# Will this change to a Trainium2 kernel pass its check?

The kernel runs 3 model parts in a row (stable3, qwenmoe, mobilellm) on the 8 cores of one Trainium2 chip. It is written with Tile and Bass and kept as a source tree under src/, which a build step joins into one file. The check builds it, runs it in the instruction-level simulator with the race detector on, and compares the outputs with a reference. The source before the change passes.

## The change

~~~diff
--- a/src/common/kernel.py
+++ b/src/common/kernel.py
@@ -19,6 +19,8 @@
             self.tiles[name] = self.sbuf.tile(list(shape), dtype, name=name, offset=self.arena.at[name])
         return self.touch(self.tiles[name])
     def bank(self, name, shape, dtype, bank):
+        if self.section and bank in self.section.banks:
+            return self.section.view(bank, shape, dtype)
         return self.touch(self.psum.tile(list(shape), dtype, name=name, offset=bank * BANK))
     def evac(self, out, in_, engine=None):
         self.turn += 1
--- a/src/common/matmul.py
+++ b/src/common/matmul.py
@@ -2,7 +2,8 @@
 def accumulate(k, out, pairs, skip=False):
     last = len(pairs) - 1
     for i, (lhsT, rhs) in enumerate(pairs):
-        k.nc.tensor.matmul(out, lhsT, rhs, start=i == 0, stop=i == last, skip_group_check=skip)
+        mm = k.nc.tensor.matmul(out, lhsT, rhs, start=i == 0, stop=i == last, skip_group_check=skip)
+    return mm
 def keep_warm(k, n):
     ps = k.bank("warm_ps", (128, 512), F32, 3)
     for _ in range(n):
--- a/src/common/norms.py
+++ b/src/common/norms.py
@@ -6,9 +6,12 @@
 STEPS = 3
 def use_roots(k):
     k.nc.scalar.preload_act_table_set(TABLES)
-def inverse_root(k, out, total, width):
-    k.nc.scalar.activation(out, total, ACT.Ln, bias=k.buf("eps")[0 : out.shape[0], :], scale=1.0 / width)
-    k.nc.scalar.activation(out, out, ACT.Exp, scale=-0.5)
+def inverse_root(k, s, out, total, width):
+    log = k.nc.scalar.activation(out, total, ACT.Ln, bias=k.buf("eps")[0 : out.shape[0], :], scale=1.0 / width)
+    if s:
+        s.wait("act", s.mark("act", log))
+    root = k.nc.scalar.activation(out, out, ACT.Exp, scale=-0.5)
+    return s and s.mark("act", root)
 def inverse_root_by_steps(k, out, total, width, v, a):
     nc, i32 = k.nc, mybir.dt.int32
     nc.vector.tensor_scalar(v, total, 1.0 / width, EPS, ALU.mult, ALU.add)
--- a/src/common/section.py
+++ b/src/common/section.py
@@ -1,13 +1,22 @@
-from src.common.types import LANES
+from src.common.arena import BANK
+from src.common.types import F32, LANES
 class Section:
-    def __init__(self, k, name):
-        self.k, self.name = k, name
+    def __init__(self, k, name, banks=()):
+        self.k, self.name, self.numbers, self.banks = k, name, banks, {}
         self.counts, self.seen, self.done, self.freed = {}, {}, {}, set()
     def __enter__(self):
         self.k.touched, self.k.section = {}, self
         self.block = self.k.tc.tile_critical(name=self.name, done=self.done)
         self.block.__enter__()
+        self.banks = {n: self.k.touch(self.k.psum.tile([128, 512], F32, name=f"{self.name}{n}", offset=n * BANK)) for n in self.numbers}
         return self
+    def view(self, n, shape, dtype):
+        view, size = self.banks[n][0 : shape[0], :], 1
+        view = view.bitcast(dtype) if dtype != F32 else view
+        for d in shape[1:]:
+            size *= d
+        names = "abcd"[: len(shape) - 1]
+        return view[:, 0:size].rearrange(f"p ({' '.join(names)}) -> p {' '.join(names)}", **dict(zip(names, shape[1:])))
     def mark(self, lane, inst):
         inst.then_inc(self.k.lanes[lane], 1)
         self.counts[lane] = self.counts.get(lane, 0) + 1
--- a/src/common/softmax.py
+++ b/src/common/softmax.py
@@ -1,8 +1,9 @@
 from src.common.types import ACT, ALU, AX
-def softmax(k, e, scores, stat, scale):
+def softmax(k, s, e, scores, stat, scale):
     nc = k.nc
-    nc.vector.tensor_reduce(stat[:, 0:1], scores, AX.X, ALU.max)
-    nc.vector.tensor_scalar(stat[:, 0:1], stat[:, 0:1], -scale, None, ALU.mult)
-    nc.scalar.activation(e, scores, ACT.Exp, bias=stat[:, 0:1], scale=scale, accum_out=stat[:, 1:2])
-    nc.vector.reciprocal(stat[:, 0:1], stat[:, 1:2])
+    s.wait("dve", s.mark("dve", nc.vector.tensor_reduce(stat[:, 0:1], scores, AX.X, ALU.max)))
+    s.wait("act", s.mark("dve", nc.vector.tensor_scalar(stat[:, 0:1], stat[:, 0:1], -scale, None, ALU.mult)))
+    e_done = s.mark("act", nc.scalar.activation(e, scores, ACT.Exp, bias=stat[:, 0:1], scale=scale, accum_out=stat[:, 1:2]))
+    s.wait("dve", e_done)
+    return e_done, s.mark("dve", nc.vector.reciprocal(stat[:, 0:1], stat[:, 1:2]))
 
--- a/src/common/transpose.py
+++ b/src/common/transpose.py
@@ -1,3 +1,3 @@
 def to_columns(k, out, block, rows):
-    k.nc.tensor.transpose(out, block, k.const.ident[0:rows, 0:rows])
+    return k.nc.tensor.transpose(out, block, k.const.ident[0:rows, 0:rows])
 
--- /dev/null
+++ b/src/mobilellm/attention.py
@@ -0,0 +1,19 @@
+import src.mobilellm.mix as mix
+import src.mobilellm.out_proj as out_proj
+import src.mobilellm.qkv as qkv
+import src.mobilellm.scores as scores
+from src.common.section import Section
+from src.common.types import ACT
+def run(k, ps_x):
+    with Section(k, "m_attention", banks=(2, 3, 4, 5, 6, 7)) as s:
+        xg, sq = qkv.norm(k, s, ps_x)
+        blocks = qkv.rotate(k, s, qkv.products(k, s, xg, sq))
+        p = scores.run(k, s, blocks)
+        pT, pnT = mix.transpose(k, s, p)
+        v = qkv.values(k, s)
+        mixT = mix.run(k, s, pT, (pnT, v))
+        out_proj.run(k, s, mixT)
+    k.nc.scalar.preload_act_table(ACT.Silu)
+def send(k, exchange):
+    exchange.send(k.buf("m_z")[:], "R p k b -> S p R k b")
+
--- a/src/mobilellm/mix.py
+++ b/src/mobilellm/mix.py
@@ -2,38 +2,49 @@
 from src.common.types import BF16, F32
 from src.common.views import steps
 from src.mobilellm.config import CHUNKS, E, GROUP, HALF, HEADS, J, KV, ROW, ROWS, S8, SEQS, UNITS
-def transpose(k):
+def transpose(k, s, p_done):
     p, pn, pT, pnT = k.buf("m_p"), k.buf("m_pn"), k.buf("m_pT"), k.buf("m_pnT")
-    ps = k.bank("m_pT_ps", (S8, J, ROWS), BF16, 5)
-    for j in range(J):
-        to_columns(k, ps[:, j, :], p[0:ROWS, j, :, :].rearrange("m w s -> m (w s)"), ROWS)
-    for h, engine in enumerate(("dve", "act")):
-        k.evac(pT[:, 2 * h : 2 * h + 2, :], ps[:, 2 * h : 2 * h + 2, :], engine)
-    ps_n = k.bank("m_pnT_ps", (SEQS, ROWS), BF16, 7)
-    to_columns(k, ps_n[:], pn[0:ROWS, :], ROWS)
-    k.evac(pnT[:], ps_n[:], "act")
-def run(k):
-    raw, v, pT, pnT, mix, mixT = k.stream["m_vraw"], k.buf("m_v"), k.buf("m_pT"), k.buf("m_pnT"), k.buf("m_mix"), k.buf("m_mixT")
-    ps = k.bank("m_mix_ps", (128, 2, SEQS, HEADS), F32, 6)
+    s.wait("pe", *p_done)
+    done = []
+    for h, lane in enumerate(("dve", "act")):
+        ps = k.bank(f"m_pT_ps{h}", (S8, J // 2, ROWS), BF16, (5, 7)[h])
+        for j in range(J // 2):
+            mm = to_columns(k, ps[:, j, :], p[0:ROWS, h * J // 2 + j, :, :].rearrange("m w s -> m (w s)"), ROWS)
+        s.wait(lane, s.mark("pe", mm))
+        done.append(s.mark(lane, k.evac(pT[:, h * J // 2 : (h + 1) * J // 2, :], ps[:], lane)))
+    ps = k.bank("m_pnT_ps", (SEQS, ROWS), BF16, 3)
+    s.wait("act", s.mark("pe", to_columns(k, ps[:], pn[0:ROWS, :], ROWS)))
+    return done, s.mark("act", k.evac(pnT[:], ps[:], "act"))
+def run(k, s, pT_done, new_done):
+    nc, raw, v, pT, pnT, mix, mixT = k.nc, k.stream["m_vraw"], k.buf("m_v"), k.buf("m_pT"), k.buf("m_pnT"), k.buf("m_mix"), k.buf("m_mixT")
+    ps = k.bank("m_mix_ps", (128, 2, SEQS, HEADS), F32, 4)
+    s.wait("pe", *pT_done)
     for u in range(UNITS):
         b, h = u // KV, u % KV
         out = steps(ps[:, 0, b, h * GROUP : h * GROUP + 1], (SEQS * HEADS, 2), (HALF * HEADS, 2), (1, GROUP))
         for pair in range(J // 2):
             rhs = steps(pT[:, 2 * pair, u * GROUP : u * GROUP + 1], (ROWS, 2), (ROW, 2), (1, GROUP))
             lhsT = raw[:, u, pair * 2 * E : (pair + 1) * 2 * E]
-            k.nc.tensor.matmul(out, lhsT, rhs, start=u + pair == 0, stop=False, skip_group_check=True)
+            nc.tensor.matmul(out, lhsT, rhs, start=u + pair == 0, stop=False, skip_group_check=True)
+    s.wait("pe", *new_done)
     for h in range(KV):
         at = slice(h * GROUP, h * GROUP + 1)
         new = steps(pnT[:, at], (ROW, 2), (HEADS, HALF), (1, GROUP))
         out = steps(ps[:, 0, 0, at], (HALF * HEADS, 2), (HEADS, HALF), (1, GROUP))
-        k.nc.tensor.matmul(out, v[:, h, :, :].rearrange("b w e -> b (w e)"), new, start=False, stop=True, skip_group_check=True)
-    for z in range(2):
-        k.evac(mix[z * 64 : (z + 1) * 64, :], ps[z * 64 : (z + 1) * 64, z, :, :].rearrange("p b h -> p (b h)"), ("dve", "act")[z])
-    ps2 = k.bank("m_fold_ps", (128, CHUNKS, SEQS), F32, 7)
-    fold = k.const.fold.rearrange("p (z m) -> p z m", z=2)
+        mm = nc.tensor.matmul(out, v[:, h, :, :].rearrange("b w e -> b (w e)"), new, start=False, stop=True, skip_group_check=True)
+    mixed = s.mark("pe", mm)
+    s.free(raw, mixed)
+    for z, lane in enumerate(("dve", "act")):
+        s.wait(lane, mixed)
+        on = slice(z * 64, (z + 1) * 64)
+        s.wait("pe", s.mark(lane, k.evac(mix[on, :], ps[on, z, :, :].rearrange("p b h -> p (b h)"), lane)))
+    return fold(k, s, mix, mixT)
+def fold(k, s, mix, mixT):
+    ps, table = k.bank("m_fold_ps", (128, CHUNKS, SEQS), F32, 7), k.const.fold.rearrange("p (z m) -> p z m", z=2)
     for h in range(KV):
         to, z = slice(h // 2 * GROUP, (h // 2 + 1) * GROUP), h % 2
         columns = steps(mix[:, h * GROUP : h * GROUP + 1], (1, GROUP), (HEADS, SEQS))
-        k.nc.tensor.matmul(ps2[:, to, :], fold[:, z, :], columns, start=h != 1, stop=h != 0)
-    k.evac(mixT[:], ps2[:], "dve")
+        mm = k.nc.tensor.matmul(ps[:, to, :], table[:, z, :], columns, start=h != 1, stop=h != 0)
+    s.wait("dve", s.mark("pe", mm))
+    return s.mark("dve", k.evac(mixT[:], ps[:], "dve"))
 
--- a/src/mobilellm/out_proj.py
+++ b/src/mobilellm/out_proj.py
@@ -1,15 +1,17 @@
 from src.common.rows import columns
 from src.common.types import F32
 from src.mobilellm.config import CHUNKS, GROUP, K, SEQS, STEP
-def run(k, exchange):
-    wo, mixT, z = k.stream["m_wo"], k.buf("m_mixT"), k.buf("m_z")
-    ps = k.bank("m_out_ps", (128, K, SEQS), F32, 4)
-    rows = [128 if c < GROUP else 64 for c in range(CHUNKS)]
-    for group in (range(GROUP), range(GROUP, CHUNKS)):
+def run(k, s, mixT_done):
+    wo, mixT, z, half = k.stream["m_wo"], k.buf("m_mixT"), k.buf("m_z"), k.buf("m_half")
+    ps = k.bank("m_out_ps", (128, K, SEQS), F32, 5)
+    s.wait("pe", mixT_done)
+    for n, group in ((128, range(GROUP)), (64, range(GROUP, CHUNKS))):
         for j in range(K):
             for c in group:
-                n, last = rows[c], c == CHUNKS - 1
-                k.nc.tensor.matmul(ps[:, j, :], wo[0:n, c, columns(j, STEP)], mixT[0:n, c, :], start=j + c == 0, stop=last, skip_group_check=True)
-    k.nc.vector.tensor_add(z[:], ps[:], k.buf("m_half")[:])
-    exchange.send(z[:], "R p k b -> S p R k b")
+                last = c == CHUNKS - 1
+                mm = k.nc.tensor.matmul(ps[:, j, :], wo[0:n, c, columns(j, STEP)], mixT[0:n, c, :], start=j + c == 0, stop=last, skip_group_check=True)
+    out = s.mark("pe", mm)
+    s.free(wo, out)
+    s.wait("dve", out)
+    s.mark("dve", k.nc.vector.tensor_add(z[:], ps[:], half[:]))
 
--- a/src/mobilellm/plan.py
+++ b/src/mobilellm/plan.py
@@ -4,26 +4,26 @@
 def buffers(a):
     a.add("m_angle16", (1, 2, 128), BF16, "start", "s_hand")
     a.add("m_angle", (128, 2), F32, "s_hand", "s_hand")
-    a.add("m_turn", (128, 2, 128), BF16, "s_hand", "m_qkv")
+    a.add("m_turn", (128, 2, 128), BF16, "s_hand", "m_attn")
     a.add("m_turn32", (128, 2, 128), F32, "s_hand", "s_hand")
-    a.add("m_qb", (128, UNITS, 128), BF16, "start", "m_scores")
-    a.add("m_kT", (128, UNITS, SPAN + 1), BF16, "q_hand", "m_scores")
-    a.add("m_xg", (128, K, SEQS), BF16, "m_qkv", "m_mix")
-    a.add("m_sq", (128, K, SEQS), BF16, "m_qkv", "m_mix")
-    a.add("m_half", (128, K, SEQS), F32, "m_qkv", "m_out")
-    a.add("m_r", (128, SEQS), F32, "m_qkv", "m_mix")
-    a.add("m_rv", (SEQS, 1), F32, "m_qkv", "m_mix")
-    a.add("m_qk", (128, len(HEAD_PAIRS), SEQS), BF16, "m_qkv", "m_qkv")
-    a.add("m_v", (SEQS, KV, 2, E), BF16, "m_qkv", "m_mix")
-    a.add("m_stat", (128, 2), F32, "m_scores", "m_scores")
-    a.add("m_e", (128, SPAN), F32, "m_scores", "m_scores")
-    a.add("m_p", (128, J, 2, S4), BF16, "start", "m_mix")
-    a.add("m_pn", (128, SEQS), BF16, "start", "m_mix")
-    a.add("m_pT", (S8, J, ROWS), BF16, "m_mix", "m_mix")
-    a.add("m_pnT", (SEQS, ROWS), BF16, "m_mix", "m_mix")
-    a.add("m_mix", (128, SEQS * HEADS), BF16, "m_mix", "m_mix")
-    a.add("m_mixT", (128, CHUNKS, SEQS), BF16, "m_mix", "m_out")
-    a.add("m_z", (128, K, SEQS), BF16, "m_out", "m_out")
+    a.add("m_qb", (128, UNITS, 128), BF16, "start", "m_attn")
+    a.add("m_kT", (128, UNITS, SPAN + 1), BF16, "q_hand", "m_attn")
+    a.add("m_xg", (128, K, SEQS), BF16, "m_attn", "m_attn")
+    a.add("m_sq", (128, K, SEQS), BF16, "m_attn", "m_attn")
+    a.add("m_half", (128, K, SEQS), F32, "m_attn", "m_out")
+    a.add("m_r", (128, SEQS), F32, "m_attn", "m_attn")
+    a.add("m_rv", (SEQS, 1), F32, "m_attn", "m_attn")
+    a.add("m_qk", (128, len(HEAD_PAIRS), SEQS), BF16, "m_attn", "m_attn")
+    a.add("m_v", (SEQS, KV, 2, E), BF16, "m_attn", "m_attn")
+    a.add("m_stat", (128, 2), F32, "m_attn", "m_attn")
+    a.add("m_e", (128, SPAN), F32, "m_attn", "m_attn")
+    a.add("m_p", (128, J, 2, S4), BF16, "start", "m_attn")
+    a.add("m_pn", (128, SEQS), BF16, "start", "m_attn")
+    a.add("m_pT", (S8, J, ROWS), BF16, "m_attn", "m_attn")
+    a.add("m_pnT", (SEQS, ROWS), BF16, "m_attn", "m_attn")
+    a.add("m_mix", (128, SEQS * HEADS), BF16, "m_attn", "m_attn")
+    a.add("m_mixT", (128, CHUNKS, SEQS), BF16, "m_attn", "m_out")
+    a.add("m_z", (128, K, SEQS), BF16, "m_attn", "m_out")
     a.add("m_zs", (128, 8, K, SEQS), BF16, "start", "m_mlp")
     a.add("m_h", (128, K, BATCH), BF16, "m_mlp", "m_mlp")
     a.add("m_sq3", (128, K, BATCH), BF16, "m_mlp", "m_mlp")
--- a/src/mobilellm/qkv.py
+++ b/src/mobilellm/qkv.py
@@ -4,40 +4,57 @@
 from src.common.types import ACT, ALU, F32
 from src.common.views import steps
 from src.mobilellm.config import E, GROUP, HALF, HEAD_PAIRS, HEADS, K, KV, PAST, ROW, SEQS, TURNS, WIDTH
-def norm(k, ps_x):
+def norm(k, s, ps_x):
     nc, g = k.nc, columns(k, "mobilellm_g_a")
-    nc.vector.tensor_mul(k.buf("m_xg")[:], ps_x[:], g.unsqueeze(2).to_broadcast([128, K, SEQS]))
-    nc.scalar.activation(k.buf("m_sq")[:], ps_x[:], ACT.Square)
-    nc.scalar.mul(k.buf("m_half")[:], ps_x[:], 0.5)
-def products(k):
+    k.touch(ps_x)
+    xg = s.mark("dve", nc.vector.tensor_mul(k.buf("m_xg")[:], ps_x[:], g.unsqueeze(2).to_broadcast([128, K, SEQS])))
+    s.wait("act", xg)
+    sq = s.mark("act", nc.scalar.activation(k.buf("m_sq")[:], ps_x[:], ACT.Square))
+    half = s.mark("act", nc.scalar.mul(k.buf("m_half")[:], ps_x[:], 0.5))
+    s.free(ps_x, half)
+    return xg, sq
+def products(k, s, xg_done, sq_done):
     nc, xg, sq, n = k.nc, k.buf("m_xg"), k.buf("m_sq"), len(HEAD_PAIRS)
-    ps = k.bank("m_qk_ps", (128, n, SEQS), F32, 6)
-    ps_ss = k.bank("m_ss_ps", (128, SEQS), F32, 5)
-    accumulate(k, ps_ss[:], [(k.const.ones[:], sq[:, j, :]) for j in range(K)])
-    inverse_root(k, k.buf("m_r")[:], ps_ss[:], WIDTH)
+    ps, ps_ss = k.bank("m_qk_ps", (128, n, SEQS), F32, 6), k.bank("m_ss_ps", (128, SEQS), F32, 5)
+    s.wait("pe", xg_done)
     for c, (name, at) in enumerate(HEAD_PAIRS):
         w = k.stream[f"m_w{name}"]
-        accumulate(k, ps[:, c, :], [(w[:, j, at : at + 128], xg[:, j, :]) for j in range(K)])
-    nc.vector.tensor_mul(k.buf("m_qk")[:], ps[:], k.buf("m_r")[:].unsqueeze(1).to_broadcast([128, n, SEQS]))
-def rotate(k):
-    qk, turn = k.buf("m_qk"), k.buf("m_turn")
+        mm = accumulate(k, ps[:, c, :], [(w[:, j, at : at + 128], xg[:, j, :]) for j in range(K)])
+        if c == 0:
+            s.wait("pe", sq_done)
+            total = s.mark("pe", accumulate(k, ps_ss[:], [(k.const.ones[:], sq[:, j, :]) for j in range(K)]))
+        if c == n - 1 or HEAD_PAIRS[c + 1][0] != name:
+            read = s.mark("pe", mm)
+            s.free(w, read)
+    s.wait("act", total)
+    r = inverse_root(k, s, k.buf("m_r")[:], ps_ss[:], WIDTH)
+    s.wait("dve", read, r)
+    return s.mark("dve", nc.vector.tensor_mul(k.buf("m_qk")[:], ps[:], k.buf("m_r")[:].unsqueeze(1).to_broadcast([128, n, SEQS])))
+def rotate(k, s, qk_done):
+    qk, turn, qb, kT = k.buf("m_qk"), k.buf("m_turn"), k.buf("m_qb"), k.buf("m_kT")
     ps = k.bank("m_turn_ps", (128, HEADS + KV, SEQS), F32, 5)
+    s.wait("pe", qk_done)
     for z, first, pairs, head, step in TURNS:
         out = steps(ps[:, head, :], (step * SEQS, pairs), (1, SEQS))
-        k.nc.tensor.matmul(out, turn[:, z, :], qk[:, first : first + pairs, :].rearrange("p c b -> p (c b)"), start=True, stop=True)
-    for w, engine in enumerate(("dve", "act")):
+        mm = k.nc.tensor.matmul(out, turn[:, z, :], qk[:, first : first + pairs, :].rearrange("p c b -> p (c b)"), start=True, stop=True)
+    turned, done = s.mark("pe", mm), []
+    for w, lane in enumerate(("dve", "act")):
         on, seqs = slice(w * 64, (w + 1) * 64), slice(w * HALF, (w + 1) * HALF)
-        blocks = steps(k.buf("m_qb")[on, 0, 0:1], (KV * (128 + GROUP), HALF), (128 + GROUP, KV), (1, GROUP), at=w * ROW)
-        k.evac(blocks, ps[on, 0:HEADS, seqs].rearrange("p (h g) b -> p b h g", g=GROUP), engine)
-        new = k.buf("m_kT")[on, :, PAST].rearrange("p (b h) -> p b h", h=KV)
-        k.evac(new, ps[on, HEADS:, seqs].rearrange("p h b -> p b h"), engine)
-def values(k):
+        s.wait(lane, turned)
+        blocks = steps(qb[on, 0, 0:1], (KV * (128 + GROUP), HALF), (128 + GROUP, KV), (1, GROUP), at=w * ROW)
+        k.evac(blocks, ps[on, 0:HEADS, seqs].rearrange("p (h g) b -> p b h g", g=GROUP), lane)
+        new = kT[on, :, PAST].rearrange("p (b h) -> p b h", h=KV)
+        done.append(s.mark(lane, k.evac(new, ps[on, HEADS:, seqs].rearrange("p h b -> p b h"), lane)))
+    return done
+def values(k, s):
     nc, xg, wv, rv = k.nc, k.buf("m_xg"), k.stream["m_wv"], k.buf("m_rv")
-    ps_r = k.bank("m_rv_ps", (SEQS, 1), F32, 7)
-    nc.tensor.matmul(ps_r[:], k.buf("m_r")[0:1, :], k.buf("one")[0:1, :], start=True, stop=True)
-    k.evac(rv[:], ps_r[:], "act")
-    ps = k.bank("m_v_ps", (SEQS, KV * E), F32, 6)
-    accumulate(k, ps[:], [(xg[:, j, :], wv[:, j, :]) for j in range(K)])
+    ps_r, ps = k.bank("m_rv_ps", (SEQS, 1), F32, 2), k.bank("m_v_ps", (SEQS, KV * E), F32, 6)
+    r = s.mark("pe", nc.tensor.matmul(ps_r[:], k.buf("m_r")[0:1, :], k.buf("one")[0:1, :], start=True, stop=True))
+    v = s.mark("pe", accumulate(k, ps[:], [(xg[:, j, :], wv[:, j, :]) for j in range(K)]))
+    s.free(wv, v)
+    s.wait("act", r)
+    r = s.mark("act", k.evac(rv[:], ps_r[:], "act"))
+    s.wait("dve", v, r)
     twice = ps[:].rearrange("b (h e) -> b h e", h=KV).unsqueeze(2).to_broadcast([SEQS, KV, 2, E])
-    nc.vector.tensor_scalar(k.buf("m_v")[:], twice, rv[:, 0:1], None, ALU.mult)
+    return s.mark("dve", nc.vector.tensor_scalar(k.buf("m_v")[:], twice, rv[:, 0:1], None, ALU.mult))
 
--- a/src/mobilellm/scores.py
+++ b/src/mobilellm/scores.py
@@ -1,15 +1,22 @@
 from src.common.softmax import softmax
 from src.common.types import ALU, F32
 from src.mobilellm.config import HALF, HEADS, J, PAST, ROW, ROWS, SCALE, SPAN, UNITS
-def run(k):
-    qb, kT = k.buf("m_qb"), k.buf("m_kT")
+def run(k, s, blocks_done):
+    nc, qb, kT = k.nc, k.buf("m_qb"), k.buf("m_kT")
     ps = k.bank("m_scores_ps", (128, SPAN), F32, 4)
+    s.wait("pe", *blocks_done)
     for u in range(UNITS):
-        k.nc.tensor.matmul(ps[:], qb[:, u, :], kT[:, u, 0:SPAN], start=u == 0, stop=u == UNITS - 1)
+        mm = nc.tensor.matmul(ps[:], qb[:, u, :], kT[:, u, 0:SPAN], start=u == 0, stop=u == UNITS - 1)
+    s.wait("dve", s.mark("pe", mm))
     e, p, pn, stat = k.buf("m_e")[0:ROWS, :], k.buf("m_p"), k.buf("m_pn"), k.buf("m_stat")[0:ROWS, :]
-    softmax(k, e, ps[0:ROWS, :], stat, SCALE)
-    for w, engine in enumerate((k.nc.vector, k.nc.gpsimd)):
+    e_done, r_done = softmax(k, s, e, ps[0:ROWS, :], stat, SCALE)
+    done = []
+    for w, (lane, engine) in enumerate((("dve", nc.vector), ("pool", nc.gpsimd))):
         on = slice(w * ROW, w * ROW + HALF * HEADS)
-        engine.tensor_scalar(p[on, :, w, :], e[on, 0:PAST].rearrange("m (j s) -> m j s", j=J), stat[on, 0:1], None, ALU.mult)
-    k.nc.gpsimd.tensor_scalar(pn[0:ROWS, :], k.const.new[0:ROWS, :], e[:, PAST:SPAN], stat[:, 0:1], ALU.mult, ALU.mult)
+        s.wait(lane, e_done, r_done)
+        past = e[on, 0:PAST].rearrange("m (j s) -> m j s", j=J)
+        done.append(s.mark(lane, engine.tensor_scalar(p[on, :, w, :], past, stat[on, 0:1], None, ALU.mult)))
+    s.wait("pool", done[-1])
+    done.append(s.mark("pool", nc.gpsimd.tensor_scalar(pn[0:ROWS, :], k.const.new[0:ROWS, :], e[:, PAST:SPAN], stat[:, 0:1], ALU.mult, ALU.mult)))
+    return done
 
--- a/src/qwenmoe/hand_over.py
+++ b/src/qwenmoe/hand_over.py
@@ -7,7 +7,7 @@
     exchange.send(k.buf("q_part")[:], "R (S i) c -> S (R i) c")
 def hand_over(k, step):
     y0, recv = k.buf("q_y0"), k.buf("q_recv")
-    ps = k.bank("q_sum_ps", (128, PASS_ON // 128, SEQS), F32, 4)
+    ps = k.bank("q_sum_ps", (128, PASS_ON // 128, SEQS), F32, 0)
     for j in range(PASS_ON // 128):
         at = columns(j, step)
         k.nc.tensor.matmul(ps[:, j, :], y0[:, at], k.const.pick_pair, start=j == 0, stop=False, skip_group_check=True)
--- a/src/qwenmoe/norm.py
+++ b/src/qwenmoe/norm.py
@@ -16,7 +16,7 @@
         else:
             nc.scalar.activation(sq[:, at], y0[:, at], ACT.Square, accum_out=total)
     nc.vector.tensor_add(stat[:, 2:3], stat[:, 0:1], stat[:, 1:2])
-    inverse_root(k, stat[:, 3:4], stat[:, 2:3], WIDTH)
+    inverse_root(k, None, stat[:, 3:4], stat[:, 2:3], WIDTH)
     nc.vector.tensor_scalar(c[:, 0:HALF], y0[:, 0:HALF], stat[:, 3:4], None, ALU.mult)
     nc.scalar.activation(c[:, HALF:], y0[:, HALF:WIDTH], ACT.Copy, scale=stat[:, 3:4])
     xT, g = k.buf("q_xT"), columns(k, "qwenmoe_g_m")
--- a/src/schedule.py
+++ b/src/schedule.py
@@ -1,13 +1,10 @@
+import src.mobilellm.attention as m_attention
 import src.mobilellm.cache as m_cache
 import src.mobilellm.config as m_config
 import src.mobilellm.enter as m_enter
 import src.mobilellm.finish as m_finish
-import src.mobilellm.mix as m_mix
 import src.mobilellm.mlp as m_mlp
-import src.mobilellm.out_proj as m_out
 import src.mobilellm.plan as m_plan
-import src.mobilellm.qkv as m_qkv
-import src.mobilellm.scores as m_scores
 import src.mobilellm.tables as m_tables
 import src.qwenmoe.down as q_down
 import src.qwenmoe.enter as q_enter
@@ -27,8 +24,8 @@
 from src.common.kernel import Kernel
 from src.common.stream import Stream
 from src.common.to_first import Gather
-from src.common.types import ACT, BF16, ENGINE, F32
-STAGES = ["start", "s_norm", "s_gate_up", "s_down", "s_hand", "q_norm", "q_gate_up", "q_down", "q_hand", "m_qkv", "m_scores", "m_mix", "m_out", "m_mlp", "m_finish", "end"]
+from src.common.types import BF16, ENGINE, F32
+STAGES = ["start", "s_norm", "s_gate_up", "s_down", "s_hand", "q_norm", "q_gate_up", "q_down", "q_hand", "m_attn", "m_out", "m_mlp", "m_finish", "end"]
 RING = 136 * 1024
 LIMIT = 207 * 1024
 ORDERED = {ENGINE.PE, ENGINE.Activation, ENGINE.DVE, ENGINE.Pool, ENGINE.SP}
@@ -97,21 +94,13 @@
         for b in range(m_cache.BATCHES):
             m_cache.run(k, b)
         q_down.Rest(k, 1).step()
-        m_qkv.norm(k, q_hand.hand_over(k, m_config.STEP))
-        m_qkv.products(k)
-        m_qkv.rotate(k)
-        m_scores.run(k)
-        third = q_down.Rest(k, 2)
-        m_mix.transpose(k)
-        m_qkv.values(k)
-        k.nc.scalar.preload_act_table(ACT.Silu)
-        m_mix.run(k)
+        m_attention.run(k, q_hand.hand_over(k, m_config.STEP))
         load(m_plan.mlp(k, ("gate", "up")))
         load(q_plan.down(k, "late", 1152, 2048))
         load(m_plan.mlp(k, ("down",)))
-        m_out.run(k, halves)
+        m_attention.send(k, halves)
         rest = Spread(k, k.buf("q_recv2")[:], stream="rows")
-        third.step()
+        q_down.Rest(k, 2).step()
         q_down.Rest(k, 3).step()
         q_down.Rest(k, 4).step()
         q_hand.scatter_rows(k, rest)
--- a/src/stable3/norm.py
+++ b/src/stable3/norm.py
@@ -16,7 +16,7 @@
     for i in range(PARTS):
         nc.vector.bn_stats(stats[:, i, :], x[:, i * w : (i + 1) * w])
     nc.vector.bn_aggr(mean[:], stats[:])
-    inverse_root(k, root[:, 0:1], mean[:, 1:2], 1)
+    inverse_root(k, None, root[:, 0:1], mean[:, 1:2], 1)
     nc.vector.scalar_tensor_tensor(root[:, 1:2], mean[:, 0:1], -1.0, root[:, 0:1], ALU.mult, ALU.mult)
     h = WIDTH // 2
     nc.vector.tensor_scalar(c[:, 0:h], x[:, 0:h], root[:, 0:1], root[:, 1:2], ALU.mult, ALU.add)
~~~

## Review

The change moves the mobilellm attention into one critical section with hand-placed semaphores. What order of stages, loads and sends does src/schedule.py set around the mobilellm attention?

~~~text
$ cat -n src/schedule.py | sed -n '24,103p'
24	from src.common.consts import Consts
25	from src.common.exchange import Spread
26	from src.common import gains, norms
27	from src.common.kernel import Kernel
28	from src.common.stream import Stream
29	from src.common.to_first import Gather
30	from src.common.types import ACT, BF16, ENGINE, F32
31	STAGES = ["start", "s_norm", "s_gate_up", "s_down", "s_hand", "q_norm", "q_gate_up", "q_down", "q_hand", "m_qkv", "m_scores", "m_mix", "m_out", "m_mlp", "m_finish", "end"]
32	RING = 136 * 1024
33	LIMIT = 207 * 1024
34	ORDERED = {ENGINE.PE, ENGINE.Activation, ENGINE.DVE, ENGINE.Pool, ENGINE.SP}
35	def plan():
36	    a = Arena(STAGES, RING, LIMIT)
37	    a.add("consts", (128, 128 + 12 + 512 + 12 + 256), BF16, "start", "end")
38	    a.add("picks", (96, 12), BF16, "start", "end")
39	    a.add("one", (128, 1), F32, "start", "end")
40	    a.add("eps", (128, 1), F32, "start", "end")
41	    gains.buffers(a)
42	    a.add("gains", (128, gains.COLUMNS), F32, "s_norm", "end")
43	    a.add("ones", (128, 128), BF16, "start", "end")
44	    s_plan.buffers(a)
45	    q_plan.buffers(a)
46	    m_plan.buffers(a)
47	    a.solve()
48	    return a
49	def run(tc, ins, outs):
50	    k = Kernel(tc, ins, outs, plan())
51	    with tc.tile_pool(name="sbuf", bufs=1) as k.sbuf, tc.psum_pool(name="psum", bufs=1) as k.psum, tc.manual_schedule(engines=ORDERED):
52	        k.stream = Stream(k, 0, RING)
53	        load = k.stream.load
54	        s_norm.load(k)
55	        k.pid = k.nc.gpsimd.partition_id()
56	        gains.load(k)
57	        k.const = Consts(k, m_tables.tables())
58	        load(s_plan.gate_up(k))
59	        q_enter.load(k)
60	        s_hand.load(k)
61	        m_enter.load(k)
62	        parts = Spread(k, k.buf("s_recv")[0:96, :])
63	        norms.use_roots(k)
64	        s_norm.run(k)
65	        gains.run(k)
66	        s_norm.transpose(k)
67	        q_enter.gates(k)
68	        s_gate_up.run(k)
69	        norms.use_roots(k)
70	        load(s_plan.down(k))
71	        s_down.run(k)
72	        s_hand.scatter(k, parts)
73	        rows = Spread(k, k.buf("q_y0")[:])
74	        load(q_plan.gate_up(k, 0) + q_plan.gate_up(k, 1))
75	        s_hand.spread(k, rows)
76	        parts = Spread(k, k.buf("q_recv")[:])
77	        m_enter.rotation(k)
78	        q_norm.run(k)
79	        q_gate_up.run(k, 0)
80	        q_gate_up.run(k, 1)
81	        for x in (2, 3):
82	            load(q_plan.gate_up(k, x))
83	            q_gate_up.run(k, x)
84	        load(q_plan.down(k, "down", 0, 1152))
85	        s_hand.store(k, k.buf("q_y0"))
86	        norms.use_roots(k)
87	        q_down.first(k)
88	        load(m_plan.cache(k, "k"))
89	        load(m_plan.qk(k))
90	        q_hand.send(k, parts)
91	        halves = Spread(k, k.buf("m_zs")[:])
92	        m_enter.clear(k)
93	        load(m_plan.cache(k, "v"))
94	        load(m_plan.v(k))
95	        load(m_plan.out(k))
96	        q_down.Rest(k, 0).step()
97	        for b in range(m_cache.BATCHES):
98	            m_cache.run(k, b)
99	        q_down.Rest(k, 1).step()
100	        m_qkv.norm(k, q_hand.hand_over(k, m_config.STEP))
101	        m_qkv.products(k)
102	        m_qkv.rotate(k)
103	        m_scores.run(k)
~~~

src/common/section.py is the file that hosts the hand-placed waits. How do mark, wait, free and exit work before the change, and which semaphore counts do they use?

~~~text
$ cat -n src/common/section.py | sed -n '1,30p'
1	from src.common.types import LANES
2	class Section:
3	    def __init__(self, k, name):
4	        self.k, self.name = k, name
5	        self.counts, self.seen, self.done, self.freed = {}, {}, {}, set()
6	    def __enter__(self):
7	        self.k.touched, self.k.section = {}, self
8	        self.block = self.k.tc.tile_critical(name=self.name, done=self.done)
9	        self.block.__enter__()
10	        return self
11	    def mark(self, lane, inst):
12	        inst.then_inc(self.k.lanes[lane], 1)
13	        self.counts[lane] = self.counts.get(lane, 0) + 1
14	        return lane, self.counts[lane]
15	    def wait(self, lane, *marks):
16	        for other, n in marks:
17	            if self.seen.get((lane, other), 0) < n:
18	                getattr(self.k.nc, LANES[lane]).wait_ge(self.k.lanes[other], n)
19	                self.seen[lane, other] = n
20	    def free(self, tile, *marks):
21	        self.freed.add(id(tile))
22	        for lane, n in marks:
23	            self.done.setdefault((self.k.lanes[lane], n), []).append(tile)
24	    def __exit__(self, *error):
25	        if not error[0]:
26	            for lane, n in self.counts.items():
27	                rest = [tile for tile in self.k.touched.values() if id(tile) not in self.freed]
28	                self.done.setdefault((self.k.lanes[lane], n), []).extend(rest)
29	        self.k.touched = self.k.section = None
30	        return self.block.__exit__(*error)
~~~

The change redirects bank in src/common/kernel.py. How do touch, buf, bank and evac work, and what does a touch within a section record?

~~~text
$ cat -n src/common/kernel.py | sed -n '1,27p'
1	import concourse.bass as bass
2	from src.common.arena import BANK
3	from src.common.types import LANES
4	class Kernel:
5	    def __init__(self, tc, ins, outs, arena):
6	        self.tc, self.nc, self.ins, self.outs, self.arena = tc, tc.nc, ins, outs, arena
7	        self.sbuf = self.psum = self.const = self.stream = self.pid = None
8	        self.tiles, self.turn = {}, 0
9	        self.touched = self.section = None
10	        self.lanes = {lane: tc.alloc_semaphore(f"lane_{lane}") for lane in LANES}
11	        self.ds = bass.ds
12	    def touch(self, tile):
13	        if self.touched is not None:
14	            self.touched[id(tile)] = tile
15	        return tile
16	    def buf(self, name):
17	        if name not in self.tiles:
18	            shape, dtype, _, _ = self.arena.want[name]
19	            self.tiles[name] = self.sbuf.tile(list(shape), dtype, name=name, offset=self.arena.at[name])
20	        return self.touch(self.tiles[name])
21	    def bank(self, name, shape, dtype, bank):
22	        return self.touch(self.psum.tile(list(shape), dtype, name=name, offset=bank * BANK))
23	    def evac(self, out, in_, engine=None):
24	        self.turn += 1
25	        if (engine or ("dve", "act")[self.turn % 2]) == "dve":
26	            return self.nc.vector.tensor_copy(out, in_)
27	        return self.nc.scalar.copy(out, in_)
~~~

Section counts start at zero per section on kernel-wide lane semaphores, and done gets the tiles given to free and, at exit, the touched tiles that were not freed; kernel.py lines 10 to 22 show touch within buf and bank. The change moves q_sum from bank 4 to bank 0. How do the sections of qwenmoe/down.py place marks and waits, and how does it use banks 0 and 1?

~~~text
$ cat -n src/qwenmoe/down.py | sed -n '1,38p'
1	from src.common.section import Section
2	from src.common.types import F32
3	from src.qwenmoe.config import BANK, CHUNKS, PARTS, PASS_ON, SPANS, TOKENS
4	LAST = len(CHUNKS) - 1
5	def rows(c):
6	    return PARTS[CHUNKS[c][1]][1]
7	def weights(k, name, c):
8	    return k.stream["q_{}{}_{}".format(name, *CHUNKS[c])]
9	def first(k):
10	    with Section(k, "q_first") as s:
11	        twice, part = k.buf("q_twice"), k.buf("q_part")
12	        banks = [k.bank(f"q_first_ps{n}", (TOKENS, BANK), F32, 5 + n) for n in range(PASS_ON // BANK)]
13	        ready = []
14	        for c in range(LAST + 1):
15	            w = weights(k, "down", c)
16	            for n, ps in enumerate(banks):
17	                mm = k.nc.tensor.matmul(ps[:], twice[0 : rows(c), c, :], w[:, n * BANK : (n + 1) * BANK], start=c == 0, stop=c == LAST)
18	                ready += [s.mark("pe", mm)] if c == LAST else []
19	        for n, ps in enumerate(banks):
20	            lane = ("dve", "act")[n % 2]
21	            s.wait(lane, ready[n])
22	            s.mark(lane, k.evac(part[:, n * BANK : (n + 1) * BANK], ps[:], lane))
23	class Rest:
24	    def __init__(self, k, n):
25	        self.k, self.n, self.done = k, n, 0
26	        self.ps = k.bank(f"q_rest_ps{n}", (TOKENS, SPANS[n][3]), F32, n % 2)
27	    def step(self, chunks=LAST + 1):
28	        k, (name, at, to, width) = self.k, SPANS[self.n]
29	        with Section(k, f"q_rest{self.n}_{self.done}") as s:
30	            ps, hidT = k.touch(self.ps), k.buf("q_hidT")
31	            for c in range(self.done, min(self.done + chunks, LAST + 1)):
32	                w = weights(k, name, c)
33	                mm = k.nc.tensor.matmul(ps[:], hidT[0 : rows(c), c, :], w[:, at : at + width], start=c == 0, stop=c == LAST)
34	            self.done, ready = c + 1, s.mark("pe", mm)
35	            if self.done > LAST:
36	                lane = ("dve", "act")[self.n % 2]
37	                s.wait(lane, ready)
38	                s.mark(lane, k.evac(k.buf("q_rest")[:, to : to + width], ps[:], lane))
~~~

Lines 10 to 38 of down.py show PE marked on the last matmul of each bank in first and once per step in Rest, and q_rest banks alternating 0 and 1, so q_sum on bank 0 follows q_rest0. The shapes in the mobilellm plan need the numbers behind them. Which values does the mobilellm config give for chunks, spans, heads, widths, turns and units?

~~~text
$ grep -rnE '^[A-Z_0-9]+(, [A-Z_0-9]+)* = |^    def |^        |^def |^    return' src/mobilellm/config.py
1:BATCH = 48
2:WIDTH = 1152
3:K = WIDTH // 128
4:STEP = 3
5:SEQS = 12
6:HALF = SEQS // 2
7:KV = 3
8:GROUP = 3
9:HEADS = KV * GROUP
10:E = 64
11:PAST = 192
12:HIDDEN = 384
13:FC = HIDDEN // 128
14:SCALE = 0.125
15:CACHES = SEQS * KV
16:UNITS = CACHES // 2
17:ROW = 64
18:ROWS = ROW + HALF * HEADS
19:S4, J = 48, 4
20:S8 = 2 * S4
21:SPAN = PAST + 1
22:CHUNKS = 6
23:HEAD_PAIRS = [("q", 0), ("q", 128), ("q", 256), ("q", 384), ("q", 448), ("k", 0), ("k", 64)]
24:TURNS = [(0, 0, 4, 0, 2), (1, 0, 4, 1, 2), (1, 4, 1, 8, 1), (0, 5, 1, 9, 1), (1, 5, 2, 10, 1)]
~~~

The mobilellm plan names stage strings for every buffer, and the arena turns them into offsets. How does the arena place buffers by stage, and what does it do when the limit is passed?

~~~text
$ cat -n src/common/arena.py | sed -n '1,32p'
1	from src.common.types import SIZE
2	BANK = 2048
3	STEP = 32
4	def per_partition(shape, dtype):
5	    n = SIZE[dtype]
6	    for d in shape[1:]:
7	        n *= d
8	    return n
9	class Arena:
10	    def __init__(self, stages, base, limit):
11	        self.order = {name: i for i, name in enumerate(stages)}
12	        self.base, self.limit = base, limit
13	        self.want, self.at = {}, {}
14	    def add(self, name, shape, dtype, first, last):
15	        assert name not in self.want, name
16	        span = (self.order[first], self.order[last])
17	        assert span[0] <= span[1], name
18	        size = -(-per_partition(shape, dtype) // STEP) * STEP
19	        self.want[name] = (shape, dtype, span, size)
20	    def solve(self):
21	        placed = []
22	        for name, (_, _, span, size) in sorted(self.want.items(), key=lambda x: (-x[1][3], x[1][2])):
23	            busy = sorted((lo, hi) for lo, hi, s in placed if s[0] <= span[1] and span[0] <= s[1])
24	            at = self.base
25	            for lo, hi in busy:
26	                if at + size <= lo:
27	                    break
28	                at = max(at, hi)
29	            assert at + size <= self.limit, f"{name}: {at + size} bytes of {self.limit}"
30	            self.at[name] = at
31	            placed.append((at, at + size, span))
32	        return max(hi for _, hi, _ in placed)
~~~

The pages under docs may state the rules of critical sections. What do the docs say on critical sections, done and semaphores?

~~~text
$ grep -rnE 'critical|then_inc|self-wait|same engine' docs
(library or docs, not printed)
~~~

The docs grep pointed to docs/trainium-docs/programming-models/02-tile.md, with a Critical sections part named in docs/SKILL.md line 168. At which lines of that page do critical sections, done and the tiles they name appear?

~~~text
$ grep -rnE 'critical|done=' docs/trainium-docs/programming-models/02-tile.md
(library or docs, not printed)
~~~

The grep pointed to 02-tile.md lines 118 to 160, which say values count from the section's entry and that a tile listed under several keys needs each of them. What does that part require of tiles, entry waits, and same-engine waits?

~~~text
$ cat -n docs/trainium-docs/programming-models/02-tile.md | sed -n '116,186p'
(library or docs, not printed)
~~~

02-tile.md line 118 says that between the instructions of a section's body Tile puts no waits, even on one engine. For a section with done=, lines 149 to 160 say that a body instruction waits for earlier work on its tensors, and that the drains stay, with a warning, if done= omits a tensor written in the context. ps_x comes from hand_over on bank 0 in the change. What does hand_over return, which engines write q_sum_ps and what stands around it in qwenmoe/hand_over.py?

~~~text
$ cat -n src/qwenmoe/hand_over.py | sed -n '1,33p'
1	from src.common.rows import columns
2	from src.common.types import F32
3	from src.qwenmoe.config import OWN, PASS_ON, TOKENS, WIDTH
4	BANK = 512
5	SEQS = 12
6	def send(k, exchange):
7	    exchange.send(k.buf("q_part")[:], "R (S i) c -> S (R i) c")
8	def hand_over(k, step):
9	    y0, recv = k.buf("q_y0"), k.buf("q_recv")
10	    ps = k.bank("q_sum_ps", (128, PASS_ON // 128, SEQS), F32, 4)
11	    for j in range(PASS_ON // 128):
12	        at = columns(j, step)
13	        k.nc.tensor.matmul(ps[:, j, :], y0[:, at], k.const.pick_pair, start=j == 0, stop=False, skip_group_check=True)
14	    for j in range(PASS_ON // 128):
15	        at = columns(j, step)
16	        k.nc.tensor.matmul(ps[:, j, :], recv[:, at], k.const.sums[0:TOKENS, :], start=False, stop=True, skip_group_check=True)
17	    return ps
18	def scatter_rows(k, exchange):
19	    exchange.send(k.buf("q_rest")[:], "R (S i) c -> S (R i) c")
20	def rows(k):
21	    x1, recv, own = k.buf("s_own"), k.buf("q_recv2"), k.buf("q_own")
22	    for n in range(WIDTH // BANK):
23	        at = slice(n * BANK, (n + 1) * BANK)
24	        ps = k.bank(f"q_row_ps{n}", (OWN, BANK), F32, n % 2)
25	        k.nc.tensor.matmul(ps[:], k.const.ident[0:OWN, 0:OWN], x1[:, at], start=True, stop=False)
26	        k.nc.tensor.matmul(ps[:], k.const.sums[0:TOKENS, :], recv[:, at], start=False, stop=True)
27	        k.evac(own[:, at], ps[:])
28	def send_rows(k, exchange):
29	    y1 = k.buf("q_y1")
30	    exchange.send(k.buf("q_own")[:], lambda r: y1[r * OWN : (r + 1) * OWN, :])
31	def store(k):
32	    k.nc.sync.dma_start(k.outs[1][0:OWN, :], k.buf("q_own")[:])
33	    k.nc.sync.dma_start(k.outs[1][OWN:, :], k.buf("q_y1")[OWN:, :])
~~~

hand_over lines 10 to 17 return the q_sum_ps tile itself. Whether the queue finishes in order is open for rotate, where the second evac of each lane carries the mark. Does gate_up.py, which the schedule runs as q_gate_up, pass with an unmarked instruction ahead of a marked one on DVE or ACT?

~~~text
$ cat -n src/qwenmoe/gate_up.py | sed -n '1,35p'
1	from src.common.section import Section
2	from src.common.types import ACT, F32
3	from src.qwenmoe.config import EXPERTS, K, LOADS, PARTS, TOKENS
4	def run(k, x):
5	    nc, n = k.nc, len(PARTS)
6	    with Section(k, f"q_gate_up{x}") as s:
7	        xT, sg, per_load = k.buf("q_xT"), k.buf(f"q_sg{x % 2}"), K // LOADS[x]
8	        hidT, twice = (k.buf(name)[:, x * n : (x + 1) * n, :] for name in ("q_hidT", "q_twice"))
9	        ps, read = {}, {}
10	        for i, name in enumerate(("gate", "up")):
11	            ps[name] = k.bank(f"q_{name}_ps{x}", (128, n, TOKENS), F32, 2 * (x % 2) + i)
12	            for j in range(K):
13	                w = k.stream[f"q_{name}{x}_{j // per_load}"]
14	                for c, (at, _) in enumerate(PARTS):
15	                    mm = nc.tensor.matmul(ps[name][:, c, :], w[:, j % per_load, at : at + 128], xT[:, j, :], start=j + c == 0, stop=j + c == K + n - 2)
16	                if (j + 1) % per_load == 0:
17	                    read[name] = s.mark("pe", mm)
18	                    s.free(w, read[name])
19	        s.wait("act", read["gate"])
20	        silu = s.mark("act", nc.scalar.activation(sg[:], ps["gate"][:], ACT.Silu))
21	        s.wait("dve", read["up"])
22	        if x < EXPERTS:
23	            up = k.buf(f"q_up{x % 2}")
24	            gates = k.buf("q_gates")[:, x : x + 1, :].to_broadcast([128, n, TOKENS])
25	            s.wait("dve", s.mark("dve", nc.vector.tensor_mul(up[:], ps["up"][:], gates)), silu)
26	            hid = s.mark("dve", nc.vector.tensor_mul(hidT, up[:], sg[:]))
27	        else:
28	            s.wait("dve", silu)
29	            hid = s.mark("dve", nc.vector.tensor_mul(hidT, ps["up"][:], sg[:]))
30	        s.wait("pool", hid)
31	        for half in range(2):
32	            to = twice.rearrange("p c (g h i) -> p c g h i", g=4, h=2)[:, :, :, half, :]
33	            copied = s.mark("pool", nc.gpsimd.tensor_copy(to, hidT[:, :, 0:48].rearrange("p c (g i) -> p c g i", g=4)))
34	        s.free(k.buf("q_hidT"), hid, copied)
35	        s.free(k.buf("q_twice"), copied)
~~~

gate_up.py lines 20 to 33 mark each DVE, ACT and Pool write, both Pool copies included, so they show no unmarked write ahead of a marked one on these engines. Do the docs say that an increment on a later instruction of one engine covers earlier ones?

~~~text
$ grep -rnE '(finish|complete|retire|execute)s? (strictly )?in (program |issue |strict |pc )?order|covers (all|the) earlier|earlier instructions? (of|on) (the same|that|its) engine|later increment|own (engine|earlier) (write|instruction)|waits? for (its|the engine'"'"'s) own' docs
(library or docs, not printed)
~~~

The docs grep named 02-psum.md line 210, which calls the ACT, DVE and Pool queues first-in first-out. Does the changed kernel pass?

## Verdict

1. The change puts the attention in one section with banks 2 to 7 as whole-bank tiles. Tile ordered each access before; inside the body the marks and waits must (02-tile.md), while Tile still orders the body with earlier work. Counts restart per section (section.py 13 and 14; 02-tile.md 147 and 157).
2. Bank 5 goes ss, turn, pT0, out: PE waits qk_done (behind Ln and Exp), then blocks_done, then pT_done. Bank 4 goes scores, mix: p_done follows e_done. Bank 6 goes qk, v: qk_done. Bank 7 goes pT1, fold: pT_done. These are closed by the change's lines.
3. Same-engine reads: Ln to Exp, the stat chain and both p products have waits. In rotate the first copy per lane is unmarked; the second copy's mark covers it if the queue finishes in order. 02-psum.md calls these queues FIFO, so likely closed.
4. Early frees: ps_x leaves at half, and ACT waited for xg; m_wq, m_wk, m_vraw, m_wv and m_wo leave after their last PE read. Bank 0 has q_rest0 before and q_rest2 after q_sum, as Tile tiles.
5. Arena: the merged m_attn stage lengthens several lifetimes, those of m_qb and m_kT among them; the full placement was not computed, so likely fits. The bitcast and rearrange view was not run, and stable3/plan.py was not read: both open, weighed low.
6. No cycle was found in the lane order; likely passes.

Forecast: passes.

## The check

~~~text
tile_stack_stable3_qwenmoe_mobilellm.py: 42 modules, 1167 lines
Relative error of output 0 in the simulator: 3.004e-03
Relative error of output 1 in the simulator: 4.586e-03
Relative error of output 2 in the simulator: 5.940e-03
1 passed
~~~

## What the pass rests on

The changed kernel passed, so the hand-placed waits suffice as run; a pass does not show which one matters. The PE wait on p_done in mix.transpose is the one order between the softmax products on DVE and Pool and the PE transposes that is visible in the change. Does its removal alone make the check fail, and with which message?

In mix.transpose the wait of PE on p_done orders the DVE and Pool writes of m_p and m_pn before the transposes that read them; between the instructions of the section's body Tile adds no wait. Without it PE can go on from the last scores matmul to the transposes while softmax still runs. Both buffers were cleared by memset, so the bytes are initialized and the race detector should name the failure. Bank 4 likely stays safe, because mix.run still waits for pT_done, which DVE and ACT mark after their score reads.

~~~diff
--- a/src/mobilellm/mix.py
+++ b/src/mobilellm/mix.py
@@ -4,7 +4,6 @@
 from src.mobilellm.config import CHUNKS, E, GROUP, HALF, HEADS, J, KV, ROW, ROWS, S8, SEQS, UNITS
 def transpose(k, s, p_done):
     p, pn, pT, pnT = k.buf("m_p"), k.buf("m_pn"), k.buf("m_pT"), k.buf("m_pnT")
-    s.wait("pe", *p_done)
     done = []
     for h, lane in enumerate(("dve", "act")):
         ps = k.bank(f"m_pT_ps{h}", (S8, J // 2, ROWS), BF16, (5, 7)[h])
~~~

The check should fail with a RaceCondition of the race detector on m_p: a DVE or Pool tensor_scalar write against a PE transpose read that nothing orders. A deadlock or a build refusal is not likely.

~~~text
tile_stack_stable3_qwenmoe_mobilellm.py: 42 modules, 1166 lines
E   concourse.bass_interp.WorkerRaceCondition: Worker process crashed during simulation: 1 (exit code 1), 2 (exit code 1), 3 (exit code 1), 4 (exit code 1), 5 (exit code 1), 6 (exit code 1), 7 (exit code 1), 8 (exit code 1)
E   Worker 1 raised bass_rust.RaceCondition: Single-core race (core 0)
E   WRITE(m_p_176) without proper synchronization with prior op READ(m_p_176) which is PE instruction #1119, but this WRITE is only synchronized with PE instructions through #1118.
E   Prior Instruction I-1744 :  PE Matmult out=[dt.bfloat16@m_attention5_1600_set:[[1024, 96], [1, 118]]] in=[dt.bfloat16@consts_117_set:[[920, 118], [1, 118]], dt.bfloat16@m_p_176_set:[[384, 118], [1, 96]]] start_tensor_calc=True stop_tensor_calc=True is_transpose=True tile_size=(128, 128) tile_position=(0, 0)  layer=timed_kernel
E   Current Instruction I-1739 :  PL TensorScalarPtr wait:S[Pool_88]>=6 out=[dt.bfloat16@m_p_176_set+24624:[[384, 54], [96, 4], [1, 48]]] in=[dt.float32@m_e_1726_set+12352:[[193, 54], [1, 192]], dt.float32@m_stat_1727_set+128:[[2, 54], [1, 1]]] op0=AluOpType.mult reverse0=False op1=AluOpType.bypass reverse1=False apply_transpose=False is_tensor_scalar_addr=False is_scalar_tensor_tensor=False is_tensor_tensor_scan=False negate_second_output=False  update:S[lane_pool]++1 layer=timed_kernel
E   Prior READ AP: PhysicalAccessPattern(ap=[[384, 118], [1, 96]], offset=0, dtype=dt.bfloat16, dynamic_ap_info=None, memref='m_p_176', memsetref='m_p_176_set', shape_register=None, bass_ap=None)
E   Current WRITE AP: PhysicalAccessPattern(ap=[[384, 54], [96, 4], [1, 48]], offset=24624, dtype=dt.bfloat16, dynamic_ap_info=None, memref='m_p_176', memsetref='m_p_176_set', shape_register=None, bass_ap=None)
E   Shadow view of prior READ:1481
E   Shadow view of current WRITE:1513
E   Prior Instruction Traceback:
E     File "test_sim_stack_stable3_qwenmoe_mobilellm.py", line 1161, in test_tile_stack_stable3_qwenmoe_mobilellm
E       _rtest()
E     File "test_sim_stack_stable3_qwenmoe_mobilellm.py", line 867, in test_tile_stack_stable3_qwenmoe_mobilellm
E       _ret = tile_stack_stable3_qwenmoe_mobilellm_kernel(tc, ins, outs)
E     File "src/main.py:27, in tile_stack_stable3_qwenmoe_mobilellm_kernel
E       schedule__run(tc, ins, outs)
E     File "src/schedule.py:97, in schedule__run
E       mobilellm_attention__run(k, qwenmoe_hand_over__hand_over(k, mobilellm_config__STEP))
E     File "src/mobilellm/attention.py:12, in mobilellm_attention__run
E       pT, pnT = mobilellm_mix__transpose(k, s, p)
E     File "src/mobilellm/mix.py:11, in mobilellm_mix__transpose
E       mm = common_transpose__to_columns(k, ps[:, j, :], p[0:mobilellm_config__ROWS, h * mobilellm_config__J // 2 + j, :, :].rearrange("m w s -> m (w s)"), mobilellm_config__ROWS)
E     File "src/common/transpose.py:2, in common_transpose__to_columns
E       return k.nc.tensor.transpose(out, block, k.const.ident[0:rows, 0:rows])
E   Current Instruction Traceback:
E     File "test_sim_stack_stable3_qwenmoe_mobilellm.py", line 1161, in test_tile_stack_stable3_qwenmoe_mobilellm
E       _rtest()
E     File "test_sim_stack_stable3_qwenmoe_mobilellm.py", line 867, in test_tile_stack_stable3_qwenmoe_mobilellm
E       _ret = tile_stack_stable3_qwenmoe_mobilellm_kernel(tc, ins, outs)
E     File "src/main.py:27, in tile_stack_stable3_qwenmoe_mobilellm_kernel
E       schedule__run(tc, ins, outs)
E     File "src/schedule.py:97, in schedule__run
E       mobilellm_attention__run(k, qwenmoe_hand_over__hand_over(k, mobilellm_config__STEP))
E     File "src/mobilellm/attention.py:11, in mobilellm_attention__run
E       p = mobilellm_scores__run(k, s, blocks)
E     File "src/mobilellm/scores.py:18, in mobilellm_scores__run
E       done.append(s.mark(lane, engine.tensor_scalar(p[on, :, w, :], past, stat[on, 0:1], None, common_types__ALU.mult)))
E   caused by RuntimeError: in instruction I-1739: OpDebugInfo(OpDebugInfoData { op_name: None, tensorizer_id: None, filename: Some("tile_stack_stable3_qwenmoe_mobilellm.py"), lineno: Some(471), bass_funcname: Some("mobilellm_scores__run"), kernel_name: Some("test_tile_stack_stable3_qwenmoe_mobilellm:timed_kernel"), 
E   (The other workers' errors are in this exception's `raised`, and on stderr.)
1 failed
~~~

## Why

In src/mobilellm/mix.py, `s.wait("pe", *p_done)` makes PE wait for the lane semaphore marks that src/mobilellm/scores.py puts on the DVE and Pool writes of m_p and the Pool write of m_pn. Per 02-tile.md, Tile puts no waits between the instructions of a tile_critical body. The changed kernel passed with that line. Without it, worker 1 (core 0) raised RaceCondition on m_p: Pool's TensorScalarPtr write against PE's transpose read. The report does not isolate the DVE write or m_pn, and no run isolates the bank reuse or the early frees. In these runs the section held with the p_done wait ahead of the transposes that read m_p and failed without it; the source before the change passed with those accesses in no section.

Read before the verdict: src/schedule.py:24-103, src/common/section.py:1-30, src/common/kernel.py:1-27, src/qwenmoe/down.py:1-38, src/common/arena.py:1-32, docs/trainium-docs/programming-models/02-tile.md:116-186, src/qwenmoe/hand_over.py:1-33, src/qwenmoe/gate_up.py:1-35.
